# Will this change to a Trainium2 kernel pass its check?

The kernel runs 3 model parts in a row (granite350, mixerl, yuan) on the 8 cores of one Trainium2 chip. It is written with Tile and Bass and kept as a source tree under src/, which a build step joins into one file. The check builds it, runs it in the instruction-level simulator with the race detector on, and compares the outputs with a reference. The source before the change passes.

## The change

~~~diff
--- a/src/common/stream.py
+++ b/src/common/stream.py
@@ -21,11 +21,16 @@
                         eng.dma_start(out=out, in_=src).then_inc(sem, 16)
                     done.setdefault((sem, 16 * len(copies)), []).extend([tile[:], *(b[:] for b in (*behind, *sent))])
                     behind = sent = ()
+    def place(self, n):
+        name, shape, parts, slot = self.plan[n]
+        if name not in self.tiles:
+            self.tiles[name] = self.arena.place(name, shape, BF, SLOT * slot)
+        return self.tiles[name]
     def _upto(self, last):
         name = None
         while name != last:
             name, shape, parts, slot = self.plan[self.n]
-            tile = self.tiles[name] = self.arena.place(name, shape, BF, SLOT * slot)
+            tile = self.place(self.n)
             yield self.nc.sync, tile, self.sems[self.n % RINGS], [(part(tile), src) for src, part in parts]
             self.n += 1
 
--- a/src/granite350/attention.py
+++ b/src/granite350/attention.py
@@ -16,6 +16,7 @@
     st.vx_ready = keys.values(S, nc, k)
     for t in scores.ORDER:
         scores.unit(S, nc, k, 0, t)
+    project(S, nc, k)
     S.pe.wait(*st.ready[1][0])
     scores.rows(S, nc, k, 0)
     nothing = lambda: None
@@ -23,9 +24,9 @@
         u = [lambda t=t: scores.unit(S, nc, k, kv + 1, t) for t in scores.ORDER]
         rows = lambda: scores.rows(S, nc, k, kv + 1)
         between = [
-            [nothing, lambda: project(S, nc, k), u[0], u[1], lambda: (u[2](), u[3]()), rows],
-            [lambda: turn(S, nc, k), u[0], u[1], u[2], u[3], rows],
-            [u[0], u[1], u[2], u[3], rows, nothing],
+            [nothing, u[0], u[1], lambda: (u[2](), u[3]()), rows, nothing],
+            [nothing, lambda: turn(S, nc, k), u[0], u[1], lambda: (u[2](), u[3]()), rows],
+            [nothing, u[0], u[1], lambda: (u[2](), u[3]()), rows, nothing],
             [nothing, lambda: flip(S, nc, k, 0), nothing, nothing, nothing, nothing],
         ][kv]
         probs.head(S, nc, k, kv, between)
@@ -36,9 +37,9 @@
     S.leave(S.pool, m.qr, m.q2, m.rope_a, m.rope_b, k.cos, k.sin)
 def project(S, nc, k):
     st = k.attn
-    S.pe.wait(S.dve, st.max_done[3])
-    st.bank3, st.rotated = query.second(S, nc, k, 3)
-    st.ready[1].append(st.bank3)
+    emptied, st.rotated = query.second(S, nc, k, 5)
+    st.ready[1].append(emptied)
+    st.exp_done[-1] = emptied[1]
 def turn(S, nc, k):
     st = k.attn
     S.pe.wait(S.dve, st.max_done[7])
--- a/src/schedule.py
+++ b/src/schedule.py
@@ -95,9 +95,12 @@
             mixer_fold.run(S, nc, k)
             between(S, nc, k)
         fold(k, 4, 5)
+        k.stream.batch("m_down", behind=(m.xt, m.ht), sent=(m.hn,))
         with k.beats.section("mixer_tokens") as S:
             tokens.run(S, nc, k)
         ex.send(m.x2full[:].bitcast(I32), m.x2b[:].bitcast(I32), repeat="R p f -> S p R f")
+        with k.beats.section("yuan_pad") as S:
+            hidden.pad(S, nc, k)
         fold(k, 5, 6)
         waiting(k, 6, 60)
         k.stream.batch("y_down2", behind=(m.x2full,), sent=(m.x2b,))
@@ -114,7 +117,7 @@
         with k.beats.section("mixer_second_down") as S:
             channels.second_down(S, nc, k)
         ex.send(flat(m.got[1]), flat(m.part[1], True), rearrange="R p (S f) -> S p R f")
-        waiting(k, 7, 24)
+        waiting(k, 7, 44)
         with k.beats.section("yuan_hidden") as S:
             yuan_norm.turn(S, nc, k)
             hidden.run(S, nc, k)
--- a/src/yuan/hidden.py
+++ b/src/yuan/hidden.py
@@ -8,28 +8,30 @@
     w = [k.stream.tiles[f"y_in{i}"] for i in range(8)]
     for mark in k.yT_ready:
         S.pe.wait(*mark)
-    def products(b):
+    def product(b, q):
         a, n = C.HID[b]
         if b >= 2:
             S.pe.wait(S.dve, k.hid_done[b - 2])
-        outs = [ar.bank(2 * (b % 2) + q)[0:n, 0:256] for q in range(2)]
-        marks.append([accumulate(S, nc, out, [(w[i][:, q, a : a + n], m.yT[:, i, :]) for i in range(8)]) for q, out in enumerate(outs)])
-    products(0)
-    products(1)
+        out = ar.bank(2 * (b % 2) + q)[0:n, 0:256]
+        marks.append(accumulate(S, nc, out, [(w[i][:, q, a : a + n], m.yT[:, i, :]) for i in range(8)]))
+    for b, q in ((0, 0), (0, 1), (1, 0)):
+        product(b, q)
     norm.factors(S, nc, k)
+    product(1, 1)
     S.dve.wait(S.act, k.rb_ready)
     for b, (a, n) in enumerate(C.HID):
         gate, up = (ar.bank(2 * (b % 2) + q)[0:n, 0:256] for q in range(2))
         tg, tu, sg = (x[b % 2][0:n, :] for x in (m.tg, m.tu, m.sg))
-        S.dve.wait(S.pe, marks[b][0])
+        S.dve.wait(S.pe, marks[2 * b])
         S.act.wait(S.dve, S.dve.mark(nc.vector.tensor_tensor(tg, gate, m.rb[0:n, :], op=ALU.mult)))
         s = S.act.mark(nc.scalar.activation(sg, tg, ACT.Silu))
-        S.dve.wait(S.pe, marks[b][1])
+        S.dve.wait(S.pe, marks[2 * b + 1])
         S.dve.settle(nc.vector.tensor_tensor(tu, up, m.rb[0:n, :], op=ALU.mult))
         S.dve.wait(S.act, s)
         k.hid_done.append(S.dve.mark(nc.vector.tensor_tensor(m.hid[0:n, b, :], tu, sg, op=ALU.mult)))
         if b + 2 < len(C.HID):
-            products(b + 2)
+            for q in range(2):
+                product(b + 2, q)
     S.leave(S.pe, m.yT, *w, *ar.pairs[0:2])
     S.leave(S.act, *m.sg, *m.tg)
     S.leave(S.dve, m.rb, m.hid, *m.tg, *m.tu, *m.sg, *ar.pairs[0:2])
@@ -42,7 +44,7 @@
             w = k.stream.tiles[f"y_down{b // 2}"]
             if t == 0:
                 S.pe.wait(S.dve, k.hid_done[b])
-            pairs.append((m.hid[0:n, b, 128 * t : 128 * t + 128], w[0:n, b % 2, 512 * q : 512 * q + 512]))
+            pairs.append((m.hid[:, b, 128 * t : 128 * t + 128], w[:, b % 2, 512 * q : 512 * q + 512]))
         p = accumulate(S, nc, bank, pairs)
         line, copy = ((S.act, nc.scalar.copy), (S.dve, nc.vector.tensor_copy))[q % 2]
         line.wait(S.pe, p)
@@ -51,4 +53,10 @@
     S.leave(S.pe, m.hid, *[k.stream.tiles[f"y_down{i}"] for i in range(3)], *pairs)
     S.leave(S.act, m.part[t], *pairs)
     S.leave(S.dve, m.part[t], *pairs)
+def pad(S, nc, k):
+    w = k.stream.place(len(k.stream.plan) - 1)
+    for t, i in ((k.y.hid, 5), (w, 1)):
+        for a, b in ((32, 64), (64, 128)):
+            S.pool.settle(nc.gpsimd.memset(t[a:b, i, :], 0.0))
+    S.leave(S.pool, k.y.hid, w)
 
~~~

## Review

The diff touches stream.place, the attention project step, the schedule batches and yuan hidden.pad. This look starts from the diff's hunk in src/schedule.py. In what order do the sections, batches and sends run around mixer_tokens, the new yuan_pad and yuan_hidden, and which batches follow the new m_down batch?

~~~text
$ cat -n src/schedule.py | sed -n '60,139p'
60	        gains = [(eng, c.gains[i], k.sems[n], list(c.gain_loads(2 * i, 2 * i + 2))) for i, (eng, n) in enumerate(((nc.scalar, "gains"), (nc.sync, "late")))]
61	        rows = (nc.sync, c.raw, k.sems["rows"], list(c.row_loads()))
62	        own = [(nc.sync, tile, k.sems[n], [(tile[:], src[:].unsqueeze(0).broadcast_to((128, 128)))]) for n, (tile, src) in k.rows.items()]
63	        cos, sin = (front.own_rows(k, n, t) for n, t in (("cos", k.cos), ("sin", k.sin)))
64	        k.stream.batch(gains[0], front.own_rows(k, "x", g.x), "wkv", cos, sin, "w_q0")
65	        with k.beats.section("granite_front") as S:
66	            front.run(S, nc, k)
67	        ex.send(g.kall[:], g.kr[:], repeat="R (j i) f -> S (R i) j f", sizes={"i": 16})
68	        ex.send(g.vall[:], g.v[:], repeat="R (j i) f -> S (R i) j f", sizes={"i": 16})
69	        with k.beats.section("granite_query") as S:
70	            query.first(S, nc, k)
71	        k.stream.batch("w_q1", "w_o1", gains[1], rows, *own, "y_in1", behind=(g.kall, g.vall), sent=(g.kr, g.v))
72	        with k.beats.section("granite_own") as S:
73	            attention.run(S, nc, k)
74	            mixout.run(S, nc, k)
75	            mlp.own(S, nc, k)
76	        ex.pair(g.xr[:], g.xo[:])
77	        k.stream.batch("y_in4", behind=(g.xr,), sent=(g.xo,))
78	        with k.beats.section("granite_other") as S:
79	            mlp.carry(k)
80	            S.act.wait(S.dve, c.turn_rows(S, nc, k.arena.bank(3)))
81	            mlp.hidden(S, nc, k, 1, lambda: yuan_fold.run(S, nc, k, (0, 1)))
82	            mlp.down(S, nc, k, lambda: yuan_fold.run(S, nc, k, (2, 3)))
83	        k.stream.batch("y_in5")
84	        ex.pair(g.got[:], g.part[:])
85	        with k.beats.section("granite_rest") as S:
86	            mlp.rest(S, nc, k)
87	        with k.beats.section("granite_output") as S:
88	            mlp.output(S, nc, k)
89	        early = slice(0, granite_config.EARLY)
90	        ex.send(m.xt[:], g.y0[early, :], rearrange="R (j i) (S f) -> S (R i) j f", sizes={"i": 16})
91	        with k.beats.section("mixer_hand") as S:
92	            hand.run(S, nc, k)
93	        ex.send(m.ht[:], m.hn[early, :], rearrange="R (j i) (S f) -> S (R i) j f", sizes={"i": 16})
94	        with k.beats.section("mixer_wait") as S:
95	            mixer_fold.run(S, nc, k)
96	            between(S, nc, k)
97	        fold(k, 4, 5)
98	        with k.beats.section("mixer_tokens") as S:
99	            tokens.run(S, nc, k)
100	        ex.send(m.x2full[:].bitcast(I32), m.x2b[:].bitcast(I32), repeat="R p f -> S p R f")
101	        fold(k, 5, 6)
102	        waiting(k, 6, 60)
103	        k.stream.batch("y_down2", behind=(m.x2full,), sent=(m.x2b,))
104	        with k.beats.section("mixer_channels") as S:
105	            channels.first(S, nc, k)
106	        ex.send(flat(m.got[0]), flat(m.part[0], True), rearrange="R p (S f) -> S p R f")
107	        with k.beats.section("mixer_second_up") as S:
108	            channels.second_up(S, nc, k)
109	        fold(k, 6, 8)
110	        waiting(k, 6, 40)
111	        with k.beats.section("mixer_output0") as S:
112	            output.run(S, nc, k, 0)
113	        ex.send(flat(m.y1[0]), m.y1o[0][:].rearrange("p j f -> p (j f)"), repeat="R p f -> S p R f")
114	        with k.beats.section("mixer_second_down") as S:
115	            channels.second_down(S, nc, k)
116	        ex.send(flat(m.got[1]), flat(m.part[1], True), rearrange="R p (S f) -> S p R f")
117	        waiting(k, 7, 24)
118	        with k.beats.section("yuan_hidden") as S:
119	            yuan_norm.turn(S, nc, k)
120	            hidden.run(S, nc, k)
121	            hidden.down(S, nc, k, 0)
122	        ex.gather(y.y0[:], g.y0[:])
123	        for t in range(2):
124	            nc.sync.dma_start(out=y.res[:, t, :], in_=m.y1[0][:, bass.ds((k.pid_sp % 4) * 2, 2), t, :])
125	        ex.send(y.got[0][:], y.part[0][:], rearrange="R p (S f) -> S p R f")
126	        with k.beats.section("mixer_output1") as S:
127	            output.run(S, nc, k, 1)
128	        ex.send(flat(m.y1[1]), m.y1o[1][:].rearrange("p j f -> p (j f)"), repeat="R p f -> S p R f")
129	        with k.beats.section("yuan_down1") as S:
130	            hidden.down(S, nc, k, 1)
131	        ex.send(y.got[1][:], y.part[1][:], rearrange="R p (S f) -> S p R f")
132	        for t in range(2):
133	            with k.beats.section(f"yuan_output{t}") as S:
134	                yuan_output.run(S, nc, k, t)
135	            ex.gather(y.y2[t][:], y.out[t][:])
136	        with tc.If(k.pid_sp == 0):
137	            store(nc, k, outs)
138	def between(S, nc, k):
139	    c = k.consts
~~~

The new m_down batch stands before mixer_tokens (line 98), yuan_pad after the x2full send (line 100), and the y_down2 batch at line 103. This look follows from the diff's hunk in src/common/stream.py. How does batch issue the loads, what do behind and sent order, and what does arena.place get for name, shape and slot?

~~~text
$ cat -n src/common/stream.py | sed -n '1,60p'
1	from src.common.arena import SLOT, SLOTS
2	from src.common.types import BF
3	RINGS = 16
4	class Stream:
5	    def __init__(self, arena, tc):
6	        self.tc, self.nc, self.arena, self.n, self.batches = tc, tc.nc, arena, 0, 0
7	        self.sems = [tc.alloc_semaphore(f"ring{i}") for i in range(RINGS)]
8	        self.plan, self.tiles = [], {}
9	    def add(self, name, shape, parts, slot=None):
10	        self.plan.append((name, shape, parts, len(self.plan) % SLOTS if slot is None else slot))
11	    def batch(self, *items, behind=(), sent=()):
12	        self.batches += 1
13	        done = {}
14	        with self.tc.tile_critical(name=f"stream{self.batches}", done=done):
15	            if behind:
16	                self.nc.sync.keepalive_nop([self.nc.sync.lower_ap(b[:]) for b in behind])
17	                self.nc.sync.clobber_nop([self.nc.sync.lower_ap(b[:]) for b in sent])
18	            for item in items:
19	                for eng, tile, sem, copies in self._upto(item) if isinstance(item, str) else [item]:
20	                    for out, src in copies:
21	                        eng.dma_start(out=out, in_=src).then_inc(sem, 16)
22	                    done.setdefault((sem, 16 * len(copies)), []).extend([tile[:], *(b[:] for b in (*behind, *sent))])
23	                    behind = sent = ()
24	    def _upto(self, last):
25	        name = None
26	        while name != last:
27	            name, shape, parts, slot = self.plan[self.n]
28	            tile = self.tiles[name] = self.arena.place(name, shape, BF, SLOT * slot)
29	            yield self.nc.sync, tile, self.sems[self.n % RINGS], [(part(tile), src) for src, part in parts]
30	            self.n += 1
~~~

Lines 9-10 and 24-30 showed that the slot is the plan index modulo SLOTS unless add is given one, that the ring is n % 16, and that a load places its tile at SLOT * slot. This look follows from self.plan and slot. Which plan entries and slots lead up to m_down and y_down2, where are the arena tiles placed, and who else reads m_down or y_down?

~~~text
$ grep -rnE 'stream\.(add|tiles|place|batch|plan)|\badd\(|SLOTS?\b|m_down|y_down|y\.hid\b|"hid"|arena\.place' src
src/schedule.py:46:    mixer_plan.loads(k.stream, mw, "m_down")
src/schedule.py:64:        k.stream.batch(gains[0], front.own_rows(k, "x", g.x), "wkv", cos, sin, "w_q0")
src/schedule.py:71:        k.stream.batch("w_q1", "w_o1", gains[1], rows, *own, "y_in1", behind=(g.kall, g.vall), sent=(g.kr, g.v))
src/schedule.py:77:        k.stream.batch("y_in4", behind=(g.xr,), sent=(g.xo,))
src/schedule.py:83:        k.stream.batch("y_in5")
src/schedule.py:103:        k.stream.batch("y_down2", behind=(m.x2full,), sent=(m.x2b,))
src/common/arena.py:2:SLOT, SLOTS = 8192, 13
src/common/arena.py:38:        t = self.arena.place(name, shape, dtype, self.at)
src/common/stream.py:1:from src.common.arena import SLOT, SLOTS
src/common/stream.py:9:    def add(self, name, shape, parts, slot=None):
src/common/stream.py:10:        self.plan.append((name, shape, parts, len(self.plan) % SLOTS if slot is None else slot))
src/common/stream.py:28:            tile = self.tiles[name] = self.arena.place(name, shape, BF, SLOT * slot)
src/granite350/query.py:13:    S.leave(S.pe, m.hT, m.qr, k.consts.ident, k.consts.zeros, ar.pairs[0], ar.pairs[2], ar.pairs[3], k.stream.tiles["w_q0"])
src/granite350/query.py:27:    wq = k.stream.tiles[f"w_q{n}"]
src/granite350/mlp.py:12:    S.leave(S.pe, m.xs, *[k.stream.tiles[f"{w}{h}"] for w in ("w_gate", "w_up") for h in range(2)], *ar.pairs)
src/granite350/mlp.py:24:            S.leave(S.pe, *[k.stream.tiles[f"{name}{h}"] for h in range(2)])
src/granite350/mlp.py:34:        w = k.stream.tiles[f"{name}{h}"]
src/granite350/mlp.py:66:        w = k.stream.tiles[f"w_down{f}"]
src/granite350/mlp.py:87:    S.leave(S.pe, m.xr, m.hidT, *m.hid, k.consts.ident, *[k.stream.tiles[f"w_down{h}"] for h in range(2)], *ar.pairs)
src/granite350/mlp.py:95:    S.leave(S.pe, m.hidT, *[k.stream.tiles[f"w_down{h}"] for h in range(2)], ar.pairs[2])
src/granite350/front.py:37:    wkv = k.stream.tiles["wkv"]
src/granite350/mixout.py:16:        wo = k.stream.tiles[f"w_o{kp}"]
src/granite350/mixout.py:20:    S.leave(S.pe, *[k.stream.tiles[f"w_o{n}"] for n in range(2)])
src/granite350/plan.py:49:    stream.add("wkv", [128, 2, 8, 256], kv)
src/granite350/plan.py:52:        stream.add(f"w_q{n}", [128, 8, 512], parts)
src/granite350/plan.py:55:        stream.add(f"w_o{kp}", [128, 4, 1024], [(wo[kp, kv], lambda t, kv=kv: t[64 * kv : 64 * kv + 64]) for kv in range(2)])
src/granite350/plan.py:58:            stream.add(f"{name}{h}", [128, 4, 1024], [(rows(name, h), lambda t: t[:])])
src/granite350/plan.py:61:        stream.add(f"w_down{f}", [128, 4, 1024], [(down[f], lambda t: t[:])])
src/granite350/attention.py:33:    S.leave(S.pe, m.hT, k.stream.tiles["w_q1"], m.kall, m.kT, m.qT, m.mrow, m.vx, m.qr, m.mixN, c.ident, c.mask, c.maskT, c.zeros, *m.p)
src/build.py:29:            out.add(n.name)
src/build.py:36:                out.add(n.id)
src/build.py:38:                out.add(n.name)
src/build.py:90:            top and self.strong.add(home)
src/build.py:96:                top and self.strong.add(home)
src/build.py:176:        seen.add(a)
src/build.py:182:        begun.add(name)
src/mixerl/tokens.py:7:    w = k.stream.tiles["m_tok"]
src/mixerl/plan.py:35:        "m_down": ([128, 4, 1024], [(w["w_c0down"].rearrange("(k p) n -> p k n", p=128), lambda t: t[:])]),
src/mixerl/plan.py:38:        stream.add(name, *every[name])
src/mixerl/channels.py:25:    w = k.stream.tiles["m_up"]
(52 lines in all)
~~~

The grep printed part of its 52 lines: granite adds at plan.py:49-61, mixer loads at src/mixerl/plan.py:35-38, SLOT 8192 and SLOTS 13; the y_down slot was not in the printed part. This look follows from src/mixerl/plan.py:35. Which offsets do x2full, x2b, hn, xt, ht and the part and got tiles take in the arena, and which weights does loads add?

~~~text
$ cat -n src/mixerl/plan.py | sed -n '1,60p'
1	from types import SimpleNamespace
2	from src.common.arena import RECV
3	from src.common.types import BF, F32
4	def tensors(ar):
5	    def at(cell, name, shape, dtype=BF, at=0, wide=False):
6	        return ar.cell(cell, "m_" + name, shape, dtype, at, wide)
7	    def recv(at, name, shape):
8	        return ar.place("m_" + name, shape, BF, RECV + at)
9	    return SimpleNamespace(
10	        hn=at("x", "hn", [128, 1024]),
11	        hj=[at("kT", f"hj{i}", [128, 1024], at=2048 * i) for i in range(3)],
12	        hT=at("qT", "hT", [128, 8, 384], wide=True),
13	        gc=at("vx", "gc", [128, 4, 384]),
14	        x2b=at("vx", "x2b", [128, 420], at=3072),
15	        part=[at("rope_a", "part0", [128, 8, 2, 128]), at("hT", "part1", [128, 8, 1, 128])],
16	        gt=at("mixT", "gt", [128, 4, 128]),
17	        x2=at("part", "x2", [128, 3, 128], F32),
18	        y1o=[at("kr", "y1o0", [128, 2, 128]), at("v", "y1o1", [128, 1, 128])],
19	        small=at("small2", "small", [128, 64], F32),
20	        b_up=at("small2", "b_up", [128, 4], F32, 256),
21	        xt=recv(8192, "xt", [128, 3, 128]),
22	        ht=recv(8960, "ht", [128, 3, 128]),
23	        x2full=recv(9728, "x2full", [128, 8, 420]),
24	        got=[recv(16448, "got0", [128, 8, 2, 128]), recv(20544, "got1", [128, 8, 1, 128])],
25	        y1=[recv(22592, "y1a", [128, 8, 2, 128]), recv(26688, "y1b", [128, 8, 1, 128])],
26	    )
27	def loads(stream, w, *names):
28	    tok = [
29	        (w["w_tu0"].rearrange("(k p) n -> p k n", p=128), lambda t: t[:, 0:1536].rearrange("p (k n) -> p k n", k=3)),
30	        (w["w_td0"].rearrange("(k p) n -> p k n", p=128), lambda t: t[:, 1536:3072].rearrange("p (k n) -> p k n", k=4)),
31	    ]
32	    every = {
33	        "m_tok": ([128, 3072], tok),
34	        "m_up": ([128, 8, 512], [(w["w_c0up"].rearrange("(p k) n -> p k n", p=128), lambda t: t[:])]),
35	        "m_down": ([128, 4, 1024], [(w["w_c0down"].rearrange("(k p) n -> p k n", p=128), lambda t: t[:])]),
36	    }
37	    for name in names:
38	        stream.add(name, *every[name])
~~~

The grep pointed to y_down without printing its slot, so the place of the padded weight tile and of y.hid stays open. This look follows from y_down and k.y.hid in the diff. At which offsets do hid and the y_in and y_down tiles lie in src/yuan/plan.py, and what shapes and parts are loaded into y_down2?

~~~text
$ cat -n src/yuan/plan.py | sed -n '1,60p'
1	from types import SimpleNamespace
2	from src.common.arena import RECV
3	from src.common.types import BF, F32
4	from src.yuan import config as C
5	def tensors(ar):
6	    def at(cell, name, shape, dtype=BF, at=0):
7	        return ar.cell(cell, "y_" + name, shape, dtype, at)
8	    def recv(at, name, shape):
9	        return ar.place("y_" + name, shape, BF, RECV + at)
10	    return SimpleNamespace(
11	        yT=at("rope_b", "yT", [128, 8, 256]),
12	        rt=at("qr", "rt", [128, 2, 128], F32),
13	        rb=at("qr", "rb", [128, 256], F32, 1024),
14	        junk=[at("xs", "junk0", [128, 1024]), at("xo", "junk1", [128, 1024])],
15	        hid=at("vx", "hid", [128, 6, 256]),
16	        tg=[at("mixT", f"tg{i}", [128, 256], F32, 1024 * i) for i in range(2)],
17	        tu=[at("mixN", f"tu{i}", [128, 256], F32, 1024 * i) for i in range(2)],
18	        sg=[at("x", f"sg{i}", [128, 256], F32, 1024 * i) for i in range(2)],
19	        part=[at("kT", f"part{i}", [128, 2048], at=4096 * i) for i in range(2)],
20	        res=at("hT", "res", [128, 2, 256]),
21	        out=[at("kr", "out0", [128, 256]), at("v", "out1", [128, 256])],
22	        small=at("small", "small", [128, 8], F32),
23	        got=[recv(28736 + 4096 * i, f"got{i}", [128, 8, 256]) for i in range(2)],
24	        y0=recv(36928, "y0all", [128, 7, 1024]),
25	        y2=[recv(4096 * i, f"y2all{i}", [128, 7, 256]) for i in range(2)],
26	    )
27	def loads_in(stream, w, blocks):
28	    for i in blocks:
29	        parts = []
30	        for half in range(2):
31	            for q, name in enumerate(("w_gate", "w_up")):
32	                row = C.HALF * half + 128 * i
33	                parts.append((w[name][row : row + 128, :], lambda t, n=2 * half + q: t[:, n, :]))
34	        stream.add(f"y_in{i}", [128, 4, C.OWN], parts)
35	def loads_down(stream, w):
36	    for i in range(3):
37	        parts = []
38	        for q in range(2):
39	            a, n = C.HID[2 * i + q]
40	            parts.append((w["w_down"][a : a + n, :], lambda t, q=q, n=n: t[0:n, q, :]))
41	        stream.add(f"y_down{i}", [128, 2, C.DIM], parts, slot=0 if i == 2 else None)
~~~

The mixer plan puts gc at vx bytes 0 to 3072 and x2b at vx 3072; the yuan plan puts hid, 3072 bytes, at vx 0, and gives y_down2 slot 0. Hazards: the pad against gc, y_down2 against other slot-0 tiles, attention banks and waits. This look follows from src/schedule.py:46. In which order are the weights added?

~~~text
$ cat -n src/schedule.py | sed -n '18,59p'
18	from src.yuan import hidden
19	from src.yuan import norm as yuan_norm
20	from src.yuan import output as yuan_output
21	from src.yuan import plan as yuan_plan
22	def setup(tc, ins, stack):
23	    nc = tc.nc
24	    k = SimpleNamespace(nc=nc)
25	    k.arena = ar = Arena(nc, stack)
26	    k.w = {n.removeprefix("granite350_"): v for n, v in ins.items() if n.startswith("granite350_")}
27	    mw = {n.removeprefix("mixerl_"): v for n, v in ins.items() if n.startswith("mixerl_")}
28	    yw = {n.removeprefix("yuan_"): v for n, v in ins.items() if n.startswith("yuan_")}
29	    k.pid_sp, k.pid_pool = nc.sync.partition_id(), nc.gpsimd.partition_id()
30	    k.g, k.m, k.y = granite_plan.tensors(ar), mixer_plan.tensors(ar), yuan_plan.tensors(ar)
31	    region = Region(ar, CONST, RECV)
32	    k.consts = c = Consts(region, granite_config.BIG)
33	    k.cos, k.sin = region("cos", [128, 32], BF, 2), region("sin", [128, 32], BF, 2)
34	    k.g_t, k.b_t, k.b_dn = (region(n, [128, 128], BF, 2) for n in ("g_t", "b_t", "b_dn"))
35	    k.b_c16 = region("b_c16", [128, 8], BF, 2)
36	    k.rows = {"g_t": (k.g_t, mw["g_t0"]), "b_t": (k.b_t, mw["b_t0"]), "b_dn": (k.b_dn, mw["b_c0down"])}
37	    k.g_a, k.g_m = (c.gain(k.w[n], granite_plan.ORDER) for n in ("g_a", "g_m"))
38	    k.g_c, k.b_c = (c.gain(mw[n], "(p k) -> p k") for n in ("g_c0", "b_c0"))
39	    k.b_tu, k.b_td, k.b_up, k.g_y = (c.turned(v) for v in (mw["b_tu0"], mw["b_td0"], mw["b_c0up"], yw["g_m"]))
40	    k.ss1, k.r1, k.ss2, k.r2 = (k.g.small[:, i : i + 1] for i in range(4))
41	    k.stream = Stream(ar, tc)
42	    granite_plan.loads(k.stream, k.w)
43	    yuan_plan.loads_in(k.stream, yw, range(0, 2))
44	    mixer_plan.loads(k.stream, mw, "m_tok", "m_up")
45	    yuan_plan.loads_in(k.stream, yw, range(2, 6))
46	    mixer_plan.loads(k.stream, mw, "m_down")
47	    yuan_plan.loads_in(k.stream, yw, range(6, 8))
48	    yuan_plan.loads_down(k.stream, yw)
49	    k.beats = Beats(tc)
50	    k.sems = {n: tc.alloc_semaphore(f"in_{n}") for n in ("x", "cos", "sin", "gains", "late", "rows", *k.rows)}
51	    return k
52	def run(tc, ins, outs):
53	    nc = tc.nc
54	    with ExitStack() as stack:
55	        k = setup(tc, ins, stack)
56	        g, m, y, c = k.g, k.m, k.y, k.consts
57	        buffers = [g.kall, g.vall, g.xr, g.got, m.xt, m.ht, m.x2full, *m.got, *m.y1, *y.got, y.y0, *y.y2]
58	        stack.enter_context(tc.manual_schedule())
59	        ex = Exchange(tc, stack, buffers, 16)
~~~

The yuan plan showed hid block 5 inside the bytes of gc at vx. This look follows from the diff context at S.leave and the m_up reader at src/mixerl/channels.py:25. Do the sections after tokens still read or write gc, m_down or other tiles at the places where the pad writes?

~~~text
$ cat -n src/mixerl/channels.py | sed -n '1,60p'
1	from src.common import norms, transpose
2	from src.common.matmul import accumulate
3	from src.common.types import ACT, BF, F32
4	from src.mixerl import config as C
5	NORM_BANKS = (4, 5, 0)
6	def norm(S, nc, k, tiles):
7	    m, c, ar = k.m, k.consts, k.arena
8	    stats = {j: m.small[:, 16 * j : 16 * j + 16] for j in tiles}
9	    for j in tiles:
10	        last = nc.vector.bn_aggr(stats[j][:, 12:14], m.x2full[:, :, 384 + 12 * j : 396 + 12 * j].bitcast(F32))
11	    S.pool.wait(S.dve, S.dve.mark(last))
12	    var = m.small[:, 16 * tiles[0] : 16 * tiles[-1] + 16].rearrange("p (j s) -> p j s", s=16)[:, :, 13]
13	    S.dve.wait(S.pool, norms.rsqrt(S, nc, var, var, 1.0, C.EPS, c.half[:].broadcast_to((128, len(tiles)))))
14	    for j in tiles:
15	        h = S.dve.mark(norms.apply(nc, m.hj[j][:].rearrange("p (c f) -> p c f", c=8), m.x2full[:, :, 128 * j : 128 * j + 128], stats[j]))
16	        S.pe.wait(S.dve, h)
17	        out = ar.bank(NORM_BANKS[j]).bitcast(BF)
18	        cols = m.hj[j][:].rearrange("p (q i) -> p i q", i=8)
19	        t = transpose.blocks(S, nc, c.ident, [out[:, 128 * i : 128 * i + 128] for i in range(8)], [cols[:, i, :] for i in range(8)])
20	        line, copy = ((S.act, nc.scalar.copy), (S.dve, nc.vector.tensor_copy))[j > 0]
21	        line.wait(S.pe, t)
22	        k.hT_ready[j] = (line, line.mark(copy(m.hT[:, :, 128 * j : 128 * j + 128], out.rearrange("p (i t) -> p i t", i=8))))
23	def up(S, nc, k, group):
24	    m, ar = k.m, k.arena
25	    w = k.stream.tiles["m_up"]
26	    for j in group:
27	        S.pe.wait(*k.hT_ready[j])
28	    cols = slice(128 * group[0], 128 * group[-1] + 128)
29	    k.gelu_done = []
30	    for n in range(4):
31	        out = ar.bank(n)[:, 0 : 128 * len(group)]
32	        t = accumulate(S, nc, out, [(w[:, i, 128 * n : 128 * n + 128], m.hT[:, i, cols]) for i in range(8)])
33	        S.act.wait(S.pe, t)
34	        k.gelu_done.append(S.act.mark(nc.scalar.activation(m.gc[:, n, cols], out, ACT.Gelu_apprx_tanh, bias=m.b_up[:, n : n + 1])))
35	def down(S, nc, k, group, part):
36	    m, ar = k.m, k.arena
37	    w = k.stream.tiles["m_down"]
38	    for mark in k.gelu_done:
39	        S.pe.wait(S.act, mark)
40	    for i, j in enumerate(group):
41	        for n in range(2):
42	            out = ar.bank(4 + 2 * i + n)
43	            t = accumulate(S, nc, out, [(m.gc[:, q, 128 * j : 128 * j + 128], w[:, q, 512 * n : 512 * n + 512]) for q in range(4)])
44	            line, copy = ((S.act, nc.scalar.copy), (S.dve, nc.vector.tensor_copy))[n]
45	            line.wait(S.pe, t)
46	            line.mark(copy(part[:, 4 * n : 4 * n + 4, i, :], out.rearrange("p (c f) -> p c f", c=4)))
47	def first(S, nc, k):
48	    m, c, ar = k.m, k.consts, k.arena
49	    group = C.GROUPS[0]
50	    k.hT_ready = {}
51	    norm(S, nc, k, group)
52	    up(S, nc, k, group)
53	    S.pe.wait(S.act, k.gelu_done[0])
54	    norm(S, nc, k, C.GROUPS[1])
55	    down(S, nc, k, group, m.part[0])
56	    S.leave(S.pe, m.hT, m.gc, c.ident, k.stream.tiles["m_up"], k.stream.tiles["m_down"], *ar.pairs, *m.hj)
57	    S.leave(S.act, m.hT, m.gc, m.b_up, m.part[0], *ar.pairs)
58	    S.leave(S.dve, m.x2full, m.hT, m.small, m.part[0], *ar.pairs, *m.hj)
59	    S.leave(S.pool, m.small, c.half)
60	def second_up(S, nc, k):
~~~

Lines 30-34 of channels answer it: after yuan_pad, up writes gc block 3, bytes 2304 to 3072 of vx at full width, over hid block 5 at bytes 2560 to 3072. This look follows from ar.cell in both plans. Do cells give one tensor per name at shared bytes, and how are owners tracked?

~~~text
$ cat -n src/common/arena.py | sed -n '1,60p'
1	from src.common.types import F32, U8
2	SLOT, SLOTS = 8192, 13
3	RING, CONST, RECV, WORK = 0, 106496, 110592, 163328
4	END = 212832
5	CELLS = dict(
6	    x=2048, y0=2048, hT=2048, rope_a=4096, rope_b=4096, kr=512, v=512, qr=2048, vx=4160, kT=8192, qT=4096, p=4096,
7	    mixT=2048, mixN=2048, small=512, small2=512, xs=2080, xo=2080, part=2048,
8	)
9	class Arena:
10	    def __init__(self, nc, stack):
11	        self.nc = nc
12	        self.base = -(-nc.sbuf_base // 32) * 32
13	        stack.enter_context(nc.sbuf_tensor("arena", [128, END], U8))
14	        at, self.cells = WORK, {}
15	        for name, size in CELLS.items():
16	            self.cells[name] = (at, at + size)
17	            at += size
18	        assert at <= END, at
19	        self.pairs = [nc.alloc_psum_tensor(f"pair{i}", [128, 1024], F32) for i in range(4)]
20	    def place(self, name, shape, dtype, offset):
21	        return self.nc.alloc_sbuf_tensor_at(name, list(shape), dtype, offset=self.base + offset)
22	    def cell(self, cell, name, shape, dtype, at=0, wide=False):
23	        a, b = self.cells[cell]
24	        size = 4 if dtype == F32 else 2
25	        for d in shape[1:]:
26	            size *= d
27	        assert wide or a + at + size <= b, (name, at, size)
28	        return self.place(name, shape, dtype, a + at)
29	    def bank(self, i):
30	        return self.pairs[i // 2][:, 512 * (i % 2) : 512 * (i % 2) + 512]
31	class Region:
32	    def __init__(self, arena, start, end):
33	        self.arena, self.at, self.end = arena, start, end
34	    def __call__(self, name, shape, dtype, size):
35	        n = size
36	        for d in shape[1:]:
37	            n *= d
38	        t = self.arena.place(name, shape, dtype, self.at)
39	        self.at += -(-n // 32) * 32
40	        assert self.at <= self.end, (name, self.at, self.end)
41	        return t
~~~

This look follows from S.leave, settle and section in yuan_pad of the diff and from behind and sent in stream.py. Where do leave and section stand in src/common, and who in src/ touches gc, GROUPS, HID and hn?

~~~text
$ grep -rnE 'GROUPS ?=|HID ?=|HALF ?=|OWN ?=|m\.hn\b|m\.gc\b|m\.x2b\b|m\.hid\[|def (leave|settle|section|mark|wait)\b|done ?=|exp_done|max_done' src
src/schedule.py:93:        ex.send(m.ht[:], m.hn[early, :], rearrange="R (j i) (S f) -> S (R i) j f", sizes={"i": 16})
src/schedule.py:100:        ex.send(m.x2full[:].bitcast(I32), m.x2b[:].bitcast(I32), repeat="R p f -> S p R f")
src/schedule.py:103:        k.stream.batch("y_down2", behind=(m.x2full,), sent=(m.x2b,))
src/common/section.py:4:    def mark(self, inst):
src/common/section.py:8:    def settle(self, inst):
src/common/section.py:11:    def wait(self, line, n):
src/common/section.py:17:        self.tc, self.name, self.done = tc, name, {}
src/common/section.py:21:        self.body = self.tc.tile_critical(name=self.name, done=self.done)
src/common/section.py:29:    def leave(self, line, *tensors):
src/common/section.py:36:    def section(self, name):
src/common/stream.py:13:        done = {}
src/common/stream.py:14:        with self.tc.tile_critical(name=f"stream{self.batches}", done=done):
src/common/consts.py:56:        done = S.dve.settle(nc.vector.tensor_copy(self.cols[:, 32 : 32 + n], out))
src/granite350/config.py:6:OWN = 16
src/granite350/probs.py:24:    S.pe.wait(S.act, st.exp_done.get(q - 2, 0))
src/granite350/probs.py:31:    st.exp_done[q] = S.act.mark(nc.scalar.activation(m.p[q % 4][:], bank, ACT.Exp, scale=C.SCORE_SCALE))
src/granite350/probs.py:40:    S.pe.wait(S.act, st.exp_done[q])
src/granite350/mlp.py:8:    k.hid_ready, k.hidT_ready, k.flip_done, k.silu_done = {}, {}, {}, {}
src/granite350/mlp.py:17:    k.silu_done = dict.fromkeys(k.silu_done, 0)
src/granite350/mlp.py:52:    k.hid_ready[f] = S.dve.mark(nc.vector.scalar_tensor_tensor(m.hid[f % 2][:], bank, factor, m.sg[f % 2][:], op0=ALU.mult, op1=ALU.mult))
src/granite350/mlp.py:58:    units = m.hid[f % 2][:].rearrange("p (c i) -> p i c", i=4)
src/granite350/front.py:38:    done = []
src/granite350/mixout.py:8:    S.pe.wait(S.act, st.exp_done[19])
src/granite350/mixout.py:9:    done = []
src/granite350/attention.py:7:        self.max_done, self.rows_done, self.exp_done, self.values_done = {}, {}, {}, {}
src/granite350/attention.py:39:    S.pe.wait(S.dve, st.max_done[3])
src/granite350/attention.py:44:    S.pe.wait(S.dve, st.max_done[7])
src/granite350/attention.py:50:    S.pe.wait(S.dve, st.max_done[15])
src/granite350/scores.py:7:    S.pe.wait(S.dve, st.max_done.get(turn - 2, 0))
src/granite350/scores.py:19:    st.max_done[turn] = S.dve.mark(inst)
src/granite350/scores.py:24:    S.pe.wait(S.dve, st.max_done[4 * kv + 3])
src/granite350/keys.py:16:    done = S.pool.mark(nc.gpsimd.tensor_copy(m.vx[:, :, :, 0:64], m.vall[:].rearrange("p j (k e) -> p j k e", k=4)))
src/mixerl/tokens.py:16:    done = []
src/mixerl/tokens.py:25:        last = nc.vector.scalar_tensor_tensor(m.x2b[:, 128 * j : 128 * j + 128], ar.bank(4 + j)[:, 0:128], k.b_td[:, j : j + 1], m.xt[:, j, :], op0=ALU.add, op1=ALU.add)
src/mixerl/tokens.py:28:        last = nc.vector.bn_stats(m.x2b[:, 384 + 12 * j : 396 + 12 * j].bitcast(F32), m.x2b[:, 128 * j : 128 * j + 128])
src/mixerl/tokens.py:30:    S.leave(S.dve, m.x2b)
src/mixerl/config.py:1:DIM, TOK_HID, HID = 1024, 512, 4096
src/mixerl/config.py:4:OWN = 128
src/mixerl/config.py:5:GROUPS = ((0, 1), (2,))
src/mixerl/hand.py:8:    norms.layernorm(S, nc, m.hn[0:EARLY, :], g.y0[0:EARLY, :], m.small[0:EARLY, 0:16], C.EPS, c.half[0:EARLY, :])
(54 lines in all)
~~~

The arena tracks no owner: place calls alloc_sbuf_tensor_at at fixed bytes (lines 20-21), and GROUPS is ((0, 1), (2,)), so up rewrites all hid block 5 columns; leave and section bodies were not shown. This look follows from alloc_sbuf_tensor_at. Does the library follow ownership or unwritten bytes of overlapping tensors when a tensor is read?

~~~text
$ grep -rnE 'def alloc_sbuf_tensor_at|[Uu]ninit|[Ss]tale|another tensor|overwritten|unwritten|last_writer|def keepalive_nop|def clobber_nop|(mem|memory)_owner|not written|never written|poison' lib/concourse
(library or docs, not printed)
~~~

The lib grep printed memory poison of private allocations (owned_host_bytes_rust.pyi lines 23-36) but not the check on reads across overlapping tensors. This look follows from the same fixed placement. Do the pages say what the simulator does when a tensor is read after an overlapping tensor was written over it?

~~~text
$ grep -rnE 'another tensor|other tensor|alloc_sbuf_tensor_at|[Uu]ninit|unwritten|[Oo]verlapping|stale|clobber_nop|live range|not been written|lifetime' docs
(library or docs, not printed)
~~~

This look follows from project, query.second(S, nc, k, 5), exp_done[-1] and ready in the diff. Which engine does second return in its marks, which banks do the probs use, and who waits on them?

~~~text
$ grep -rnE 'def (second|first|unit|rows|head|score|project|values|turn|flip)|bank ?=|\.bank\(|bank3|rotated|ready\[|ready =|return .*(S\.|mark)|exp_done|max_done' src/granite350
src/granite350/query.py:5:def first(S, nc, k):
src/granite350/query.py:10:    ready = (S.dve, S.dve.mark(combine(nc.vector, k, 0)))
src/granite350/query.py:16:def second(S, nc, k, bank):
src/granite350/query.py:19:    emptied = S.act.mark(nc.scalar.activation(m.q2[:], k.arena.bank(bank), ACT.Copy, scale=k.r1))
src/granite350/query.py:25:    return (S.act, emptied), (S.pool, S.pool.mark(combine(nc.gpsimd, k, 1)))
src/granite350/query.py:26:def project(S, nc, k, n, bank):
src/granite350/query.py:28:    return accumulate(S, nc, k.arena.bank(bank), [(k.g.hT[:, i, :], wq[:, i, :]) for i in range(8)])
src/granite350/query.py:31:    return rope.products(nc, k, k.arena.bank(bank), k.g.rope_a[:, half], k.g.rope_b[:, half])
src/granite350/query.py:35:def turn(S, nc, k, kv, bank, ready):
src/granite350/query.py:38:    bank = k.arena.bank(bank).bitcast(BF)
src/granite350/query.py:44:    return line, line.mark(copy(m.qT[0:64, kv].rearrange("p j g i -> p g j i"), src))
src/granite350/probs.py:9:def head(S, nc, k, kv, between):
src/granite350/probs.py:23:    bank = k.arena.bank(4 + q % 2)
src/granite350/probs.py:24:    S.pe.wait(S.act, st.exp_done.get(q - 2, 0))
src/granite350/probs.py:31:    st.exp_done[q] = S.act.mark(nc.scalar.activation(m.p[q % 4][:], bank, ACT.Exp, scale=C.SCORE_SCALE))
src/granite350/probs.py:34:    return k.arena.bank(6 + kv % 2)[:, 0:260].rearrange("p (t e) -> p t e", t=4)
src/granite350/probs.py:40:    S.pe.wait(S.act, st.exp_done[q])
src/granite350/mlp.py:16:    k.hid_ready = dict.fromkeys(k.hid_ready, 0)
src/granite350/mlp.py:35:        S.pe.wait(S.dve, ready[h])
src/granite350/mlp.py:37:            out = k.arena.bank(4 * b + 2 * q + n)
src/granite350/mlp.py:39:    return marks[2:]
src/granite350/mlp.py:44:    bank = k.arena.bank(4 * (f // 2) + f % 2)
src/granite350/mlp.py:51:    bank = k.arena.bank(4 * (f // 2) + 2 + f % 2)
src/granite350/mlp.py:52:    k.hid_ready[f] = S.dve.mark(nc.vector.scalar_tensor_tensor(m.hid[f % 2][:], bank, factor, m.sg[f % 2][:], op0=ALU.mult, op1=ALU.mult))
src/granite350/mlp.py:53:def flip(S, nc, k, f):
src/granite350/mlp.py:55:    out = k.arena.bank(f).bitcast(BF)
src/granite350/mlp.py:56:    S.pe.wait(S.dve, k.hid_ready[f])
src/granite350/mlp.py:62:    k.hidT_ready[f] = (line, line.mark(copy(m.hidT[:, f].rearrange("p k t -> p (k t)"), out[:, 0:512])))
src/granite350/mlp.py:67:        S.pe.wait(*k.hidT_ready[2 * b + f])
src/granite350/mlp.py:69:        mark = accumulate(S, nc, k.arena.bank(4 + 2 * b + n), pairs, first=f == 0, last=f == 1)
src/granite350/mlp.py:70:    return mark
src/granite350/mlp.py:79:    S.dve.mark(nc.vector.scalar_tensor_tensor(m.x1[:, 0:512], ar.bank(4), C.RESIDUAL, m.x1[:, 0:512], op0=ALU.mult, op1=ALU.add))
src/granite350/mlp.py:84:            S.act.mark(nc.scalar.activation(m.part[:, half], ar.bank(6 + n), ACT.Copy, scale=C.RESIDUAL))
src/granite350/mlp.py:86:            S.dve.mark(nc.vector.tensor_scalar(m.part[:, half], ar.bank(6 + n), C.RESIDUAL, None, op0=ALU.mult))
src/granite350/mlp.py:92:    k.hidT_ready = {f: (S.act, 0) for f in range(4)}
src/granite350/mlp.py:94:    S.dve.mark(nc.vector.scalar_tensor_tensor(m.x1[:, 512:1024], ar.bank(5), C.RESIDUAL, m.x1[:, 512:1024], op0=ALU.mult, op1=ALU.add))
src/granite350/front.py:29:        out = ar.bank(h).bitcast(BF)
src/granite350/front.py:36:    c.turn_masks(S, nc, ar.bank(4), mask)
src/granite350/front.py:43:            t = accumulate(S, nc, ar.bank(2 + n)[:, 0:256], pairs, first=h == 0, last=h == 1)
src/granite350/front.py:48:    S.dve.settle(rope.products(nc, k, ar.bank(2)[:, 0:256], a, b))
(80 lines in all)
~~~

The Tile page (02-tile.md:154) says that tensors given common bytes by alloc_sbuf_tensor_at, with distinct names, count as aliases, whose accesses Tile orders at the edges of a section body and outside it; the printed pages did not show how the simulator treats a read through the older name. query.py:19-25 shows second returning an ACT mark, as probs.py:24 waits for. Does the changed kernel read the padded hid rows after gc has taken their bytes, and is that reported?

## Verdict

1. The change zeroes hid rows 32 to 128 of block 5 in yuan_pad, before mixer_channels, and makes down read 128 rows of hid and y_down. Before, down read only 0:n, rows written by hidden.run.
2. hid is at vx byte 0 (yuan/plan.py:15), and block 5 is bytes 5*256*2=2560 to 3072. gc is at vx byte 0 (mixerl/plan.py:13), and block 3 is bytes 3*384*2=2304 to 3072.
3. up (channels.py:30-34) writes gc[:, n, cols] for GROUPS (0, 1) and (2,), 384 columns in sum, over the padded bytes. It runs at schedule.py:105 and likely at 108, after the pad.
4. Nothing in the diff zeroes the bytes again. hidden.down then reads gc's bytes as hid. The pad, up and down stand in different sections, and Tile orders such aliases at the edges of section bodies (02-tile.md:154), so no race is expected between them.
5. The weight rows are zero, so finite Gelu values would not change the sum. A report of a read of another tensor's bytes weighs most; the printed lines do not show that check, so this is open.
6. y_down2 in slot 0 shares with m_tok (likely index 13), read by tokens before the pad; the leave there was not read.
7. Attention: second returns an ACT mark (query.py:19-25), and probs.py:24 waits on ACT for q-2=-1, which guards bank 5 afterwards. Earlier users of bank 5 and other readers of bank3 were not read: open.
8. hn appears in hand.py:8 and schedule.py:93 in the printed lines; its clobber is likely harmless.

Forecast: bad read.

## The check

~~~text
tile_stack_granite350_mixerl_yuan.py: 37 modules, 1316 lines
E   concourse.bass_interp.WorkerFailure: Worker process crashed during simulation: 1 (exit code 1), 2 (exit code 1), 3 (exit code 1), 4 (exit code 1), 5 (exit code 1), 6 (exit code 1), 7 (exit code 1), 8 (exit code 1)
E   Worker 1 raised RuntimeError: Attempt to read data for sbuf tensor timed_kernel/y_hid_161 (id: 70) accessed memory that's potentially conflicting with
E     - timed_kernel/m_gc_139 (debug: Some(OpDebugInfo(OpDebugInfoData { op_name: None, tensorizer_id: None, filename: Some("tile_stack_granite350_mixerl_yuan.py"), lineno: Some(30), bass_funcname: Some("common_arena__Arena.place"), kernel_name: Some("test_tile_stack_granite350_mixerl_yuan:timed_kernel"), 
E    [len(self.mem_ids) = 129]
E   caused by RuntimeError: in instruction I-2207: OpDebugInfo(OpDebugInfoData { op_name: None, tensorizer_id: None, filename: Some("tile_stack_granite350_mixerl_yuan.py"), lineno: Some(319), bass_funcname: Some("common_matmul__accumulate"), kernel_name: Some("test_tile_stack_granite350_mixerl_yuan:timed_kernel"), 
E   (The other workers' errors are in this exception's `raised`, and on stderr.)
1 failed
~~~

## Finding the cause

The result answers it: the check reports a read of y_hid on bytes last written through m_gc, in accumulate, so zero weights do not excuse it. This look follows from m_gc and src/mixerl/channels.py:60. Which section reads gc last, and which tensors does each engine leave there, so that a later pad of hid is ordered behind it?

~~~text
$ cat -n src/mixerl/channels.py | sed -n '60,85p'
60	def second_up(S, nc, k):
61	    m, ar = k.m, k.arena
62	    k.hT_ready = {j: (S.act, 0) for j in C.GROUPS[1]}
63	    up(S, nc, k, C.GROUPS[1])
64	    S.leave(S.pe, m.hT, m.gc, k.stream.tiles["m_up"], *ar.pairs[0:2])
65	    S.leave(S.act, m.gc, m.b_up, *ar.pairs[0:2])
66	    nc.scalar.preload_act_table(ACT.Silu)
67	def second_down(S, nc, k):
68	    m, ar = k.m, k.arena
69	    k.gelu_done = []
70	    down(S, nc, k, C.GROUPS[1], m.part[1])
71	    S.leave(S.pe, m.gc, k.stream.tiles["m_down"], ar.pairs[2])
72	    S.leave(S.act, m.part[1], ar.pairs[2])
73	    S.leave(S.dve, m.part[1], ar.pairs[2])
~~~

This look follows from settle and leave in the diff's pad. What do settle, leave and section do?

~~~text
$ cat -n src/common/section.py | sed -n '1,50p'
1	class Line:
2	    def __init__(self, eng, sem):
3	        self.eng, self.sem, self.n, self.met = eng, sem, 0, {}
4	    def mark(self, inst):
5	        inst.then_inc(self.sem, 1)
6	        self.n += 1
7	        return self.n
8	    def settle(self, inst):
9	        self.wait(self, self.mark(inst))
10	        return self.n
11	    def wait(self, line, n):
12	        if n > self.met.get(line, 0):
13	            self.eng.wait_ge(line.sem, n)
14	            self.met[line] = n
15	class Section:
16	    def __init__(self, tc, sems, name):
17	        self.tc, self.name, self.done = tc, name, {}
18	        nc = tc.nc
19	        self.pe, self.act, self.dve, self.pool = (Line(e, s) for e, s in zip((nc.tensor, nc.scalar, nc.vector, nc.gpsimd), sems))
20	    def __enter__(self):
21	        self.body = self.tc.tile_critical(name=self.name, done=self.done)
22	        self.body.__enter__()
23	        return self
24	    def __exit__(self, *exc):
25	        for line in (self.pe, self.act, self.dve, self.pool):
26	            if line.n:
27	                self.done.setdefault((line.sem, line.n), [])
28	        return self.body.__exit__(*exc)
29	    def leave(self, line, *tensors):
30	        if line.n:
31	            self.done.setdefault((line.sem, line.n), []).extend(t[:] for t in tensors)
32	class Beats:
33	    def __init__(self, tc):
34	        self.tc, self.k = tc, 0
35	        self.sets = [[tc.alloc_semaphore(f"{e}{i}") for e in ("pe", "act", "dve", "pool")] for i in range(2)]
36	    def section(self, name):
37	        self.k += 1
38	        return Section(self.tc, self.sets[self.k % 2], name)
~~~

This look follows from pad, the function that the diff adds at the end of src/yuan/hidden.py. Which lines of pad write hid and the y_down2 weight, and which hid rows does down read?

~~~text
$ cat -n src/yuan/hidden.py | sed -n '1,62p'
1	from src.common.matmul import accumulate
2	from src.common.types import ACT, ALU
3	from src.yuan import config as C
4	from src.yuan import norm
5	def run(S, nc, k):
6	    m, ar = k.y, k.arena
7	    k.hid_done, marks = [], []
8	    w = [k.stream.tiles[f"y_in{i}"] for i in range(8)]
9	    for mark in k.yT_ready:
10	        S.pe.wait(*mark)
11	    def product(b, q):
12	        a, n = C.HID[b]
13	        if b >= 2:
14	            S.pe.wait(S.dve, k.hid_done[b - 2])
15	        out = ar.bank(2 * (b % 2) + q)[0:n, 0:256]
16	        marks.append(accumulate(S, nc, out, [(w[i][:, q, a : a + n], m.yT[:, i, :]) for i in range(8)]))
17	    for b, q in ((0, 0), (0, 1), (1, 0)):
18	        product(b, q)
19	    norm.factors(S, nc, k)
20	    product(1, 1)
21	    S.dve.wait(S.act, k.rb_ready)
22	    for b, (a, n) in enumerate(C.HID):
23	        gate, up = (ar.bank(2 * (b % 2) + q)[0:n, 0:256] for q in range(2))
24	        tg, tu, sg = (x[b % 2][0:n, :] for x in (m.tg, m.tu, m.sg))
25	        S.dve.wait(S.pe, marks[2 * b])
26	        S.act.wait(S.dve, S.dve.mark(nc.vector.tensor_tensor(tg, gate, m.rb[0:n, :], op=ALU.mult)))
27	        s = S.act.mark(nc.scalar.activation(sg, tg, ACT.Silu))
28	        S.dve.wait(S.pe, marks[2 * b + 1])
29	        S.dve.settle(nc.vector.tensor_tensor(tu, up, m.rb[0:n, :], op=ALU.mult))
30	        S.dve.wait(S.act, s)
31	        k.hid_done.append(S.dve.mark(nc.vector.tensor_tensor(m.hid[0:n, b, :], tu, sg, op=ALU.mult)))
32	        if b + 2 < len(C.HID):
33	            for q in range(2):
34	                product(b + 2, q)
35	    S.leave(S.pe, m.yT, *w, *ar.pairs[0:2])
36	    S.leave(S.act, *m.sg, *m.tg)
37	    S.leave(S.dve, m.rb, m.hid, *m.tg, *m.tu, *m.sg, *ar.pairs[0:2])
38	def down(S, nc, k, t):
39	    m, ar = k.y, k.arena
40	    for q in range(4):
41	        bank = ar.bank(4 * (1 - t) + q)
42	        pairs = []
43	        for b, (a, n) in enumerate(C.HID):
44	            w = k.stream.tiles[f"y_down{b // 2}"]
45	            if t == 0:
46	                S.pe.wait(S.dve, k.hid_done[b])
47	            pairs.append((m.hid[:, b, 128 * t : 128 * t + 128], w[:, b % 2, 512 * q : 512 * q + 512]))
48	        p = accumulate(S, nc, bank, pairs)
49	        line, copy = ((S.act, nc.scalar.copy), (S.dve, nc.vector.tensor_copy))[q % 2]
50	        line.wait(S.pe, p)
51	        line.mark(copy(m.part[t][:, 512 * q : 512 * q + 512], bank))
52	    pairs = ar.pairs[2:4] if t == 0 else ar.pairs[0:2]
53	    S.leave(S.pe, m.hid, *[k.stream.tiles[f"y_down{i}"] for i in range(3)], *pairs)
54	    S.leave(S.act, m.part[t], *pairs)
55	    S.leave(S.dve, m.part[t], *pairs)
56	def pad(S, nc, k):
57	    w = k.stream.place(len(k.stream.plan) - 1)
58	    for t, i in ((k.y.hid, 5), (w, 1)):
59	        for a, b in ((32, 64), (64, 128)):
60	            S.pool.settle(nc.gpsimd.memset(t[a:b, i, :], 0.0))
61	    S.leave(S.pool, k.y.hid, w)
~~~

This look follows from C.HID and the rows 32 to 128 of the diff. How many rows does the last hid block have, and which of the zeroed rows does hidden.run leave unwritten?

~~~text
$ grep -rnE = src/yuan/config.py
1:DIM, HALF, OWN = 2048, 1024, 688
2:EPS = 1e-6
3:TILES = 2
4:HID = [(128 * i, min(128, OWN - 128 * i)) for i in range(6)]
5:COLS = 256
~~~

This look follows from the cell vx that hid and gc share. Which other tensors are placed in vx?

~~~text
$ grep -rnE '"vx"|m_tok|hidden\.pad|yuan_pad' src
src/schedule.py:44:    mixer_plan.loads(k.stream, mw, "m_tok", "m_up")
src/schedule.py:102:        with k.beats.section("yuan_pad") as S:
src/schedule.py:103:            hidden.pad(S, nc, k)
src/granite350/plan.py:17:        vx=at("vx", "vx", [128, 8, 4, 65]),
src/mixerl/tokens.py:7:    w = k.stream.tiles["m_tok"]
src/mixerl/plan.py:13:        gc=at("vx", "gc", [128, 4, 384]),
src/mixerl/plan.py:14:        x2b=at("vx", "x2b", [128, 420], at=3072),
src/mixerl/plan.py:33:        "m_tok": ([128, 3072], tok),
src/yuan/plan.py:15:        hid=at("vx", "hid", [128, 6, 256]),
~~~

second_down reads gc last (channels.py:70-71). HID gives the last block 688-640=48 rows, so rows 32 to 48 of hid must be zeroed before DVE writes them, and the weight rows before the y_down2 load. This look follows from norm.factors in hidden.py:19. Which Pool work already stands in the yuan_hidden section, and would a memset there meet it?

~~~text
$ cat -n src/yuan/norm.py | sed -n '1,60p'
1	from src.common import norms, transpose
2	from src.common.types import ALU, BF
3	from src.yuan import config as C
4	def turn(S, nc, k):
5	    m, c, ar = k.y, k.consts, k.arena
6	    y1 = k.m.y1[0]
7	    k.yT_ready = []
8	    for h in range(2):
9	        bank = ar.bank(4 + h).bitcast(BF)
10	        outs = [bank[:, 256 * i + 128 * t : 256 * i + 128 * t + 128] for i in range(4) for t in range(2)]
11	        srcs = [y1[:, i, t, :] for i in range(4 * h, 4 * h + 4) for t in range(2)]
12	        p = transpose.blocks(S, nc, c.ident, outs, srcs)
13	        line, copy = ((S.act, nc.scalar.copy), (S.dve, nc.vector.tensor_copy))[h]
14	        line.wait(S.pe, p)
15	        k.yT_ready.append((line, line.mark(copy(m.yT[:, 4 * h : 4 * h + 4, :].rearrange("p i t -> p (i t)"), bank))))
16	    rows = [(m.junk[t][:].rearrange("p (c f) -> p c f", c=8), y1[:, :, t, :], m.small[:, t : t + 1]) for t in range(2)]
17	    S.pool.wait(S.act, norms.square_sum(S, nc, *rows[0]))
18	    S.pool.wait(S.dve, S.dve.mark(nc.vector.tensor_tensor_reduce(rows[1][0], rows[1][1], rows[1][1], 1.0, 0.0, ALU.mult, ALU.add, rows[1][2])))
19	    k.r_ready = norms.rsqrt(S, nc, m.small[:, 2:4], m.small[:, 0:2], 1 / C.HALF, C.EPS, c.half[:].broadcast_to((128, 2)))
20	def factors(S, nc, k):
21	    m, c, ar = k.y, k.consts, k.arena
22	    S.dve.wait(S.pool, k.r_ready)
23	    for t in range(2):
24	        d = nc.vector.tensor_copy(m.rt[:, t, :], m.small[:, 2 + t : 3 + t].broadcast_to((128, 128)))
25	    S.pe.wait(S.dve, S.dve.mark(d))
26	    out = ar.bank(6)[:, 0:256]
27	    for t in range(2):
28	        p = nc.tensor.transpose(out[:, 128 * t : 128 * t + 128], m.rt[:, t, :], c.ident32[:])
29	    S.act.wait(S.pe, S.pe.mark(p))
30	    k.rb_ready = S.act.mark(nc.scalar.copy(m.rb[:], out))
31	    S.leave(S.pe, k.m.y1[0], m.rt, c.ident, c.ident32, *ar.pairs[2:4])
32	    S.leave(S.act, k.m.y1[0], m.yT, m.junk[0], m.small, m.rb, *ar.pairs[2:4])
33	    S.leave(S.dve, k.m.y1[0], m.junk[1], m.yT, m.rt, m.small, ar.pairs[2])
34	    S.leave(S.pool, m.small, c.half)
~~~

norm.py:17-19 answers it: Pool waits and hands r_ready to DVE from the rsqrt in turn, which runs before hidden.run, so memsets placed in run follow that Pool work. With hid zeroed behind the last gc reader, and DVE waiting before it writes hid, do the reads of hid find their own bytes?

The message names a read of y_hid on bytes conflicting with m_gc, in accumulate. down now reads all 128 rows of hid (hidden.py:47), while hidden.run writes 48 rows of block 5 (config.py:4, 688-640). The rest rests on pad, which the change runs as yuan_pad before mixer_channels. hid and gc both start at byte 0 of vx; up then writes gc block 3 over block 5 of hid (channels.py:34, GROUPS (0, 1) and (2,)), so rows 48 to 128 were last written through gc. The zeroing of hid must follow second_down, the last reader of gc (channels.py:70-71), and precede the DVE write of block 5, since rows 32 to 48 overlap. The weight zeroing stays, because it must precede the y_down2 load.

~~~diff
--- a/src/yuan/hidden.py
+++ b/src/yuan/hidden.py
@@ -5,6 +5,8 @@
 def run(S, nc, k):
     m, ar = k.y, k.arena
     k.hid_done, marks = [], []
+    for lo, hi in ((32, 64), (64, 128)):
+        padded = S.pool.settle(nc.gpsimd.memset(m.hid[lo:hi, 5, :], 0.0))
     w = [k.stream.tiles[f"y_in{i}"] for i in range(8)]
     for mark in k.yT_ready:
         S.pe.wait(*mark)
@@ -28,12 +30,14 @@
         S.dve.wait(S.pe, marks[2 * b + 1])
         S.dve.settle(nc.vector.tensor_tensor(tu, up, m.rb[0:n, :], op=ALU.mult))
         S.dve.wait(S.act, s)
+        S.dve.wait(S.pool, padded)
         k.hid_done.append(S.dve.mark(nc.vector.tensor_tensor(m.hid[0:n, b, :], tu, sg, op=ALU.mult)))
         if b + 2 < len(C.HID):
             for q in range(2):
                 product(b + 2, q)
     S.leave(S.pe, m.yT, *w, *ar.pairs[0:2])
     S.leave(S.act, *m.sg, *m.tg)
+    S.leave(S.pool, m.hid)
     S.leave(S.dve, m.rb, m.hid, *m.tg, *m.tu, *m.sg, *ar.pairs[0:2])
 def down(S, nc, k, t):
     m, ar = k.y, k.arena
@@ -55,8 +59,7 @@
     S.leave(S.dve, m.part[t], *pairs)
 def pad(S, nc, k):
     w = k.stream.place(len(k.stream.plan) - 1)
-    for t, i in ((k.y.hid, 5), (w, 1)):
-        for a, b in ((32, 64), (64, 128)):
-            S.pool.settle(nc.gpsimd.memset(t[a:b, i, :], 0.0))
-    S.leave(S.pool, k.y.hid, w)
+    for a, b in ((32, 64), (64, 128)):
+        S.pool.settle(nc.gpsimd.memset(w[a:b, 1, :], 0.0))
+    S.leave(S.pool, w)
 
~~~

The check likely passes: the zeros of hid are written through y_hid in yuan_hidden, after the last gc read, and DVE waits for Pool before it writes hid. The weight zeros still precede the y_down2 load. Whether another fault of the attention change stands behind this one has not been ruled out.

~~~text
tile_stack_granite350_mixerl_yuan.py: 37 modules, 1319 lines
E   concourse.bass_interp.WorkerRaceCondition: Worker process crashed during simulation: 1 (exit code 1), 2 (exit code 1), 3 (exit code 1), 4 (exit code 1), 5 (exit code 1), 6 (exit code 1), 7 (exit code 1), 8 (exit code 1)
E   Worker 1 raised bass_rust.RaceCondition: Serialization hazard (Pool instruction with Q7 core 2 writing SBUF partitions 32-47 then Pool instruction with Q7 core 0 writing SBUF partitions 32-47): the earlier instruction is Pool instruction #37 and engine Pool is only synchronized with Pool instructions through #36 when the current instruction issues; two Q7 cores both reading, or both writing, the same 16 SBUF partitions at the same time can corrupt data and hang the Pool engine (seen on trn2 hardware). Make the Pool engine wait for the earlier instruction's completion before it issues the current one.
E   Earlier instruction:
E   I-2030 :  PL TensorTensor wait:S[pool1]>=19 out=[dt.float32@timed_kernel/y_small_173_set+2:[[8, 128], [1, 2]]] in=[dt.float32@timed_kernel/y_small_173_set+2:[[8, 128], [1, 2]], dt.float32@timed_kernel/half_184_set:[[1, 128], [0, 2]]] op=AluOpType.pow  update:S[pool1]++1 layer=timed_kernel
E   Current instruction:
E   I-2031 :  PL Memset wait:S[pe1]>=100 out=[dt.bfloat16@timed_kernel/y_hid_161_set+50432:[[1536, 32], [1, 256]]] mode=Const constant=0  update:S[pool1]++1 layer=timed_kernel
E   (The other workers' errors are in this exception's `raised`, and on stderr.)
1 failed
~~~

The race detector names the first hid memset (I-2031) behind the rsqrt on Pool (I-2030), which Pool had not waited for. With Pool waiting on its own last mark before the memset, does the check find any further fault?

The message names a serialization hazard on Pool: I-2030, a TensorTensor with ALU pow on y_small, and I-2031, the first memset of y_hid, both write SBUF partitions 32 to 47 on different Q7 cores. I-2030 is likely the end of the rsqrt of yuan/norm.py:19, handed to DVE through k.r_ready (norm.py:22), but Pool itself does not wait for it. The first patch placed the memset straight behind it in hidden.run; settle (section.py:8-10) waits after its own instruction and not before. I-2030 increments pool1, and Line.n counts the marks of that line (section.py:4-7), so a wait of Pool on S.pool.n covers it. The change's early pad stood in a section of its own, apart from the rsqrt.

~~~diff
--- a/src/yuan/hidden.py
+++ b/src/yuan/hidden.py
@@ -5,6 +5,7 @@
 def run(S, nc, k):
     m, ar = k.y, k.arena
     k.hid_done, marks = [], []
+    S.pool.wait(S.pool, S.pool.n)
     for lo, hi in ((32, 64), (64, 128)):
         padded = S.pool.settle(nc.gpsimd.memset(m.hid[lo:hi, 5, :], 0.0))
     w = [k.stream.tiles[f"y_in{i}"] for i in range(8)]
~~~

The check likely passes: Pool waits for the increment of the rsqrt instruction before the first memset of hid, settle orders the second memset after the first, and DVE still waits for both before it writes hid. Faults behind this point of the run have not been seen yet.

~~~text
tile_stack_granite350_mixerl_yuan.py: 37 modules, 1320 lines
Relative error of output 0 in the simulator: 1.540e-03
Relative error of output 1 in the simulator: 3.784e-03
Relative error of output 2 in the simulator: 4.885e-03
1 passed
~~~

The fix was run again with one part left out at a time (lines of the changed kernel):
- src/yuan/hidden.py:8: needed; without it: E   NameError: name 'padded' is not defined
- src/yuan/hidden.py:31: needed; without it: E   concourse.bass_interp.WorkerRaceCondition: Worker process crashed during simulation: 1 (exit code 1), 2 (exit code 1), 3 (exit code 1), 4 (exit code 1), 5 (exit code 1), 6 (exit code 1), 7 (exit c
- src/yuan/hidden.py:37: not needed, the check passes without it.
- src/yuan/hidden.py:58: not needed, the check passes without it.

What is left of the fix, which passes:

~~~diff
--- a/src/yuan/hidden.py
+++ b/src/yuan/hidden.py
@@ -5,6 +5,9 @@
 def run(S, nc, k):
     m, ar = k.y, k.arena
     k.hid_done, marks = [], []
+    S.pool.wait(S.pool, S.pool.n)
+    for lo, hi in ((32, 64), (64, 128)):
+        padded = S.pool.settle(nc.gpsimd.memset(m.hid[lo:hi, 5, :], 0.0))
     w = [k.stream.tiles[f"y_in{i}"] for i in range(8)]
     for mark in k.yT_ready:
         S.pe.wait(*mark)
@@ -28,6 +31,7 @@
         S.dve.wait(S.pe, marks[2 * b + 1])
         S.dve.settle(nc.vector.tensor_tensor(tu, up, m.rb[0:n, :], op=ALU.mult))
         S.dve.wait(S.act, s)
+        S.dve.wait(S.pool, padded)
         k.hid_done.append(S.dve.mark(nc.vector.tensor_tensor(m.hid[0:n, b, :], tu, sg, op=ALU.mult)))
         if b + 2 < len(C.HID):
             for q in range(2):
~~~

## Why

The change makes down in src/yuan/hidden.py read all 128 rows of hid, while hidden.run writes 48 rows of block 5. Its yuan_pad section zeroes rows 32 to 128 of that block before mixer_channels; gc and hid both start at byte 0 of cell vx, and up in src/mixerl/channels.py then writes gc block 3 over hid block 5. The first run reported a read of y_hid conflicting with m_gc; the last run, with the zeroing in hidden.run behind a Pool wait, passed.

The first try took memsets in hidden.run to follow norm.turn's Pool work: they were placed behind it, but Pool had not waited for I-2030, and that run stopped at a serialization hazard.

In these runs, down's read of hid failed where gc had last written rows of block 5, and held where every row read was last written through hid.

Read before the verdict: src/schedule.py:60-139, src/common/stream.py:1-60, src/mixerl/plan.py:1-60, src/yuan/plan.py:1-60, src/schedule.py:18-59, src/mixerl/channels.py:1-60, src/common/arena.py:1-60.
